# Will this change to a Trainium2 kernel pass its check?

The kernel runs 3 model parts in a row (gte, moonl, ernie) on the 8 cores of one Trainium2 chip. It is written with Tile and Bass and kept as a source tree under src/, which a build step joins into one file. The check builds it, runs it in the instruction-level simulator with the race detector on, and compares the outputs with a reference. The source before the change passes.

## The change

~~~diff
--- a/src/common/exchange.py
+++ b/src/common/exchange.py
@@ -1,12 +1,11 @@
 ALL = [list(range(8))]
-def send(tc, pieces, out):
-    with tc.collective(replica_groups=ALL, shared_outs=[out], sems=1) as cc:
-        total = 0
-        for dst, src, form, pattern in pieces:
-            total += cc.remote_dma_broadcast_einops(dst, src, remote_sem=cc.sems[0], **{form: pattern})
-        cc.wait_inc(cc.sems[0], total, acquire=[out])
-def gather(tc, out, mine):
-    send(tc, [(out, mine, "repeat", "R p f -> S p R f")], out)
-def scatter(tc, out, mine):
-    send(tc, [(out, mine, "rearrange", "R p S f -> S p R f")], out)
+def opened(tc, landing, sems):
+    return tc.collective(replica_groups=ALL, shared_outs=landing, sems=sems)
+def send(cc, sem, out, mine, form, pattern):
+    n = cc.remote_dma_broadcast_einops(out, mine, remote_sem=cc.sems[sem], **{form: pattern})
+    cc.wait_inc(cc.sems[sem], n, acquire=[out])
+def gather(cc, sem, out, mine):
+    send(cc, sem, out, mine, "repeat", "R p f -> S p R f")
+def scatter(cc, sem, out, mine):
+    send(cc, sem, out, mine, "rearrange", "R p S f -> S p R f")
 
--- a/src/schedule.py
+++ b/src/schedule.py
@@ -25,8 +25,12 @@
 def run(tc, ins, outs):
     nc = tc.nc
     a, s = Arena(nc), sems.alloc(tc)
-    c, g = consts.place(a), gte_plan.place(a)
-    y0_dram = nc.dram_tensor("y0_gathered", [8, 80, 768], BF)
+    c, g, m, e = consts.place(a), gte_plan.place(a), moonl_plan.place(a), ernie_plan.place(a)
+    y0_dram, y1_dram = nc.dram_tensor("y0_gathered", [8, 80, 768], BF), nc.dram_tensor("y1_gathered", [8, 64, 1024], BF)
+    landing = [t[:] for t in (*g.mix, g.x1_all, g.y_all, y0_dram, m.h_all, m.lk_all, m.mix, m.h2_all, m.y_all, y1_dram, e.x_all, e.z_all, e.y_all)]
+    with tc.manual_schedule(), exchange.opened(tc, landing, 14) as cc:
+        program(tc, nc, ins, outs, cc, a, s, c, g, m, e, y0_dram, y1_dram)
+def program(tc, nc, ins, outs, cc, a, s, c, g, m, e, y0_dram, y1_dram):
     pid = nc.sync.partition_id()
     gte_rows.run(tc, nc, c, g, a, s, ins, nc.vector.partition_id())
     consts.build(nc, c)
@@ -34,59 +38,56 @@
     gte_mix.load_weights(nc, g, ins)
     gte_ffn.load_weights(nc, g, ins)
     gte_project.run(tc, nc, c, g, a, s)
+    moonl_load.load_weights(nc, m, ins)
+    moonl_load.load_ffn_weights(nc, m, ins)
+    ernie_load.load_angles(nc, e, ins)
     consts.vector_columns(nc, c, a.bank_bf(7))
     gte_attend.run(nc, c, g, a)
-    exchange.send(tc, [(g.mix[i][:], g.mix_send[i][:], "rearrange", "R p S i -> S p R i") for i in range(1)], g.mix[0][:])
-    exchange.send(tc, [(g.mix[1][:], g.mix_send[1][:], "rearrange", "R p S i -> S p R i")], g.mix[1][:])
+    for i in range(2):
+        exchange.scatter(cc, i, g.mix[i][:], g.mix_send[i][:])
     gte_mix.run(nc, c, g, a)
-    exchange.gather(tc, g.x1_all[:], g.x1[:].rearrange("p m r -> p (m r)"))
+    exchange.gather(cc, 2, g.x1_all[:], g.x1[:].rearrange("p m r -> p (m r)"))
+    moonl_load.load_mix_weights(nc, m, ins)
+    moonl_load.load_angles(nc, m, ins, pid)
     gte_ffn.run(nc, g, a)
-    exchange.scatter(tc, g.y_all[:], g.y_send[:])
-    gte_finish.run(nc, c, g, a)
-    gte_finish.rows(nc, c, g, a)
-    exchange.send(tc, [(y0_dram[:], g.y0_rows[:], "repeat", "R p f -> S R p f")], y0_dram[:])
-    gte_finish.store(nc, y0_dram, outs[0])
-    m = moonl_plan.place(a)
-    y1_dram = nc.dram_tensor("y1_gathered", [8, 64, 1024], BF)
-    moonl_load.load_angles(nc, m, ins, pid)
-    moonl_load.load_weights(nc, m, ins)
-    moonl_load.load_mix_weights(nc, m, ins)
-    moonl_load.load_ffn_weights(nc, m, ins)
+    exchange.scatter(cc, 3, g.y_all[:], g.y_send[:])
     moonl_load.pack(nc, m)
     moonl_load.spread_angles(nc, m)
     moonl_load.turn_angles(nc, c, m, a)
     nc.gpsimd.memset(m.lk[:], 0.0)
+    gte_finish.run(nc, c, g, a)
     moonl_enter.normed(nc, c, m, a, g.y0)
-    exchange.gather(tc, m.h_all[:], m.h[:].rearrange("p k i -> p (k i)"))
+    exchange.gather(cc, 4, m.h_all[:], m.h[:].rearrange("p k i -> p (k i)"))
     moonl_enter.latents(nc, c, m, a)
-    exchange.send(tc, [(m.lk_all[:].rearrange("p k (r i) -> p k r i", r=8), m.lk[:], "repeat", "R p k i -> S p k R i")], m.lk_all[:])
+    exchange.send(cc, 5, m.lk_all[:].rearrange("p k (r i) -> p k r i", r=8), m.lk[:], "repeat", "R p k i -> S p k R i")
+    gte_finish.rows(nc, c, g, a)
+    exchange.send(cc, 6, y0_dram[:], g.y0_rows[:], "repeat", "R p f -> S R p f")
+    ernie_load.load_weights(nc, e, ins)
+    ernie_load.load_ffn_weights(nc, e, ins)
     moonl_project.run(nc, m, a)
     moonl_attend.run(nc, c, m, a)
-    exchange.scatter(tc, m.mix[:], m.mix_send[:])
-    moonl_mix.run(nc, c, m, a, g.y0)
-    exchange.gather(tc, m.h2_all[:], m.h2[:].rearrange("p k i -> p (k i)"))
-    moonl_ffn.run(nc, m, a)
-    exchange.scatter(tc, m.y_all[:], m.y_send[:])
-    moonl_finish.run(nc, c, m, a)
-    moonl_finish.rows(nc, c, m, a)
-    exchange.send(tc, [(y1_dram[:], m.y1_rows[:], "repeat", "R p f -> S R p f")], y1_dram[:])
-    nc.sync.dma_start(out=outs[1][:].rearrange("(r p) f -> r p f", r=8), in_=y1_dram[:])
-    e = ernie_plan.place(a)
-    ernie_load.load_angles(nc, e, ins)
-    ernie_load.load_weights(nc, e, ins)
-    ernie_load.load_ffn_weights(nc, e, ins)
+    exchange.scatter(cc, 7, m.mix[:], m.mix_send[:])
+    gte_finish.store(nc, y0_dram, outs[0])
     ernie_load.load_values(nc, e, ins)
     ernie_load.build_turn(nc, c, e, a.bank_bf(7))
+    moonl_mix.run(nc, c, m, a, g.y0)
+    exchange.gather(cc, 8, m.h2_all[:], m.h2[:].rearrange("p k i -> p (k i)"))
+    moonl_ffn.run(nc, m, a)
+    exchange.scatter(cc, 9, m.y_all[:], m.y_send[:])
     ernie_load.turn_keys(nc, c, e, a, ins)
+    moonl_finish.run(nc, c, m, a)
     ernie_enter.slices(nc, e, m.y1)
-    exchange.scatter(tc, e.x_all[:], e.x_send[:])
+    exchange.scatter(cc, 10, e.x_all[:], e.x_send[:])
+    moonl_finish.rows(nc, c, m, a)
     ernie_enter.normed(nc, c, e, a)
     ernie_enter.project(nc, c, e, a)
+    exchange.send(cc, 11, y1_dram[:], m.y1_rows[:], "repeat", "R p f -> S R p f")
     ernie_attend.run(nc, c, e, a)
     ernie_mix.part(nc, c, e, a)
-    exchange.gather(tc, e.z_all[:], e.z_part[:])
+    exchange.gather(cc, 12, e.z_all[:], e.z_part[:])
+    nc.sync.dma_start(out=outs[1][:].rearrange("(r p) f -> r p f", r=8), in_=y1_dram[:])
     ernie_mix.normed(nc, c, e, a)
     ernie_ffn.run(nc, e, a)
-    exchange.gather(tc, e.y_all[:], e.y_part[:])
+    exchange.gather(cc, 13, e.y_all[:], e.y_part[:])
     ernie_finish.run(nc, c, e, a, outs[2])
 
~~~

## Review

The change opens one collective with 14 semaphores and a manual schedule around the whole program. How does the unchanged src/schedule.py order the stages and which names does it import?

~~~text
$ cat -n src/schedule.py | sed -n '1,60p'
1	from src.common import consts, exchange, sems
2	from src.common.arena import BF, Arena
3	from src.ernie import attend as ernie_attend
4	from src.ernie import enter as ernie_enter
5	from src.ernie import ffn as ernie_ffn
6	from src.ernie import finish as ernie_finish
7	from src.ernie import load as ernie_load
8	from src.ernie import mix as ernie_mix
9	from src.ernie import plan as ernie_plan
10	from src.gte import attend as gte_attend
11	from src.gte import ffn as gte_ffn
12	from src.gte import finish as gte_finish
13	from src.gte import mix as gte_mix
14	from src.gte import plan as gte_plan
15	from src.gte import project as gte_project
16	from src.gte import rows as gte_rows
17	from src.moonl import attend as moonl_attend
18	from src.moonl import enter as moonl_enter
19	from src.moonl import ffn as moonl_ffn
20	from src.moonl import finish as moonl_finish
21	from src.moonl import load as moonl_load
22	from src.moonl import mix as moonl_mix
23	from src.moonl import plan as moonl_plan
24	from src.moonl import project as moonl_project
25	def run(tc, ins, outs):
26	    nc = tc.nc
27	    a, s = Arena(nc), sems.alloc(tc)
28	    c, g = consts.place(a), gte_plan.place(a)
29	    y0_dram = nc.dram_tensor("y0_gathered", [8, 80, 768], BF)
30	    pid = nc.sync.partition_id()
31	    gte_rows.run(tc, nc, c, g, a, s, ins, nc.vector.partition_id())
32	    consts.build(nc, c)
33	    consts.load_vectors(nc, c, ins)
34	    gte_mix.load_weights(nc, g, ins)
35	    gte_ffn.load_weights(nc, g, ins)
36	    gte_project.run(tc, nc, c, g, a, s)
37	    consts.vector_columns(nc, c, a.bank_bf(7))
38	    gte_attend.run(nc, c, g, a)
39	    exchange.send(tc, [(g.mix[i][:], g.mix_send[i][:], "rearrange", "R p S i -> S p R i") for i in range(1)], g.mix[0][:])
40	    exchange.send(tc, [(g.mix[1][:], g.mix_send[1][:], "rearrange", "R p S i -> S p R i")], g.mix[1][:])
41	    gte_mix.run(nc, c, g, a)
42	    exchange.gather(tc, g.x1_all[:], g.x1[:].rearrange("p m r -> p (m r)"))
43	    gte_ffn.run(nc, g, a)
44	    exchange.scatter(tc, g.y_all[:], g.y_send[:])
45	    gte_finish.run(nc, c, g, a)
46	    gte_finish.rows(nc, c, g, a)
47	    exchange.send(tc, [(y0_dram[:], g.y0_rows[:], "repeat", "R p f -> S R p f")], y0_dram[:])
48	    gte_finish.store(nc, y0_dram, outs[0])
49	    m = moonl_plan.place(a)
50	    y1_dram = nc.dram_tensor("y1_gathered", [8, 64, 1024], BF)
51	    moonl_load.load_angles(nc, m, ins, pid)
52	    moonl_load.load_weights(nc, m, ins)
53	    moonl_load.load_mix_weights(nc, m, ins)
54	    moonl_load.load_ffn_weights(nc, m, ins)
55	    moonl_load.pack(nc, m)
56	    moonl_load.spread_angles(nc, m)
57	    moonl_load.turn_angles(nc, c, m, a)
58	    nc.gpsimd.memset(m.lk[:], 0.0)
59	    moonl_enter.normed(nc, c, m, a, g.y0)
60	    exchange.gather(tc, m.h_all[:], m.h[:].rearrange("p k i -> p (k i)"))
~~~

Lines 25 to 60 gave the old order as far as the gather of m.h_all, and lines 9, 14 and 23 import the three plan files. Hazards to name: shared arena bytes, semaphore counts, and engine order. Where does src/gte/plan.py place each tensor?

~~~text
$ cat -n src/gte/plan.py | sed -n '1,47p'
1	from types import SimpleNamespace
2	from src.common.arena import BF, F32
3	def place(a):
4	    p = SimpleNamespace()
5	    p.wq = a.at("w0", 0, "gte_wq", [128, 6, 384])
6	    p.wk = a.at("w0", 4608, "gte_wk", [128, 6, 384])
7	    p.wv = a.at("w0", 9216, "gte_wv", [128, 6, 192])
8	    p.wo_a = a.at("w0", 11520, "gte_wo_a", [128, 4, 768])
9	    p.wo_b = a.at("w0", 17664, "gte_wo_b", [64, 4, 768])
10	    p.gate = a.at("w0", 23808, "gte_gate", [128, 6, 384])
11	    p.up = a.at("w0", 28416, "gte_up", [128, 6, 384])
12	    p.down = a.at("w0", 33024, "gte_down", [128, 3, 768])
13	    p.rows = a.at("kv", 0, "gte_rows", [128, 5, 768])
14	    p.cs = a.at("kv", 7680, "gte_cs", [128, 2, 5, 32])
15	    p.cs4 = a.at("kv", 8320, "gte_cs4", [128, 2, 5, 128])
16	    p.xt = a.at("kv", 10880, "gte_xt", [128, 6, 640])
17	    p.xq = a.at("kv", 18560, "gte_xq", [128, 6, 320])
18	    p.cst = a.at("kv", 22400, "gte_cst", [128, 2, 640])
19	    p.csq = a.at("kv", 24960, "gte_csq", [128, 2, 320])
20	    p.qt = a.at("kv", 26240, "gte_qt", [128, 2, 320])
21	    p.kt = a.at("kv", 27520, "gte_kt", [128, 2, 640])
22	    p.va = a.at("kv", 30080, "gte_va", [128, 5, 3, 128])
23	    p.t = [a.at("kv", 33920 + 1280 * i, f"gte_t{i}", [128, 320], F32) for i in range(4)]
24	    p.brow = a.at("kv", 39040, "gte_brow", [1, 2, 384])
25	    p.bv = a.at("kv", 40576, "gte_bv", [1, 192])
26	    p.bcol = a.at("kv", 40960, "gte_bcol", [128, 6], F32)
27	    p.xown = a.at("kv", 40992, "gte_xown", [128, 6, 80])
28	    p.pt = [a.at("act", 3200 * i, f"gte_pt{i}", [128, 5, 320]) for i in range(3)]
29	    p.diag = [a.at("act", 17792 + 640 * i, f"gte_diag{i}", [128, 320]) for i in range(3)]
30	    p.negm = a.at("act", 19712, "gte_negm", [128, 16], F32)
31	    p.rec = a.at("act", 19776, "gte_rec", [64, 320], F32)
32	    p.mix_send = [a.at("act", 21056, "gte_mix_send0", [128, 8, 40]), a.at("act", 21696, "gte_mix_send1", [64, 8, 40])]
33	    p.mix = [a.at("rx", 27648, "gte_mix0", [128, 8, 40]), a.at("rx", 28288, "gte_mix1", [64, 8, 40])]
34	    p.zb = a.at("act", 22336, "gte_zb", [128, 6, 80])
35	    p.c = a.at("act", 23296, "gte_c", [128, 6, 80], F32)
36	    p.sq = a.at("act", 25216, "gte_sq", [128, 6, 80])
37	    p.r = a.at("act", 26176, "gte_r", [128, 80], F32)
38	    p.n = a.at("act", 26496, "gte_n", [128, 6, 80], F32)
39	    p.x1 = a.at("act", 28416, "gte_x1", [128, 6, 80])
40	    p.y0 = a.at("act", 29376, "gte_y0", [128, 6, 80])
41	    p.y0_rows = a.at("act", 30336, "gte_y0_rows", [80, 768])
42	    p.x1_all = a.at("rx", 0, "gte_x1_all", [128, 8, 480])
43	    p.act = [a.at("act", 31872 + 1280 * i, f"gte_act{i}", [128, 320], F32) for i in range(2)]
44	    p.hid = a.at("act", 34432, "gte_hid", [128, 3, 640])
45	    p.y_send = a.at("act", 0, "gte_y_send", [128, 8, 480])
46	    p.y_all = a.at("rx", 8192, "gte_y_all", [128, 8, 480])
47	    return p
~~~

The GTE plan places weights in w0, rows and keys in kv, mix0 and mix1 at rx 27648 and 28288, x1_all at rx 0, y_all at rx 8192, and further tensors in act. Which of these bytes does src/moonl/plan.py also use?

~~~text
$ cat -n src/moonl/plan.py | sed -n '1,48p'
1	from types import SimpleNamespace
2	from src.common.arena import BF, F32
3	def place(a):
4	    p = SimpleNamespace()
5	    p.wq = a.at("w1", 0, "moonl_wq", [128, 8, 192])
6	    p.wq4 = a.at("w1", 3072, "moonl_wq4", [128, 8, 256])
7	    p.wkv = a.at("w1", 7168, "moonl_wkv", [128, 8, 320])
8	    p.lift = a.at("w1", 12288, "moonl_lift", [128, 2, 256])
9	    p.lift4 = a.at("w1", 13312, "moonl_lift4", [128, 2, 256])
10	    p.gate = a.at("w1", 16384, "moonl_gate", [128, 8, 352])
11	    p.up = a.at("w1", 22016, "moonl_up", [128, 8, 352])
12	    p.down = a.at("w1", 27648, "moonl_down", [128, 3, 1024])
13	    p.wo = a.at("w0", 0, "moonl_wo", [128, 8, 1024])
14	    p.cs = a.at("act", 35840, "moonl_cs", [128, 2, 4, 16])
15	    p.cs8 = a.at("act", 36096, "moonl_cs8", [128, 2, 4, 128])
16	    p.cos = a.at("act", 38144, "moonl_cos", [128, 512])
17	    p.sin = a.at("act", 39168, "moonl_sin", [128, 512])
18	    p.own_cs = a.at("act", 40192, "moonl_own_cs", [64, 2, 16])
19	    p.own_cs4 = a.at("act", 40256, "moonl_own_cs4", [64, 2, 64])
20	    p.own_cos = a.at("act", 40512, "moonl_own_cos", [64, 64])
21	    p.own_sin = a.at("act", 40640, "moonl_own_sin", [64, 64])
22	    p.sq = a.at("act", 22336, "moonl_sq", [128, 8, 64])
23	    p.r = a.at("act", 23360, "moonl_r", [128, 64], F32)
24	    p.h = a.at("act", 23616, "moonl_h", [128, 8, 64])
25	    p.lk = a.at("act", 24640, "moonl_lk", [128, 3, 64])
26	    p.kt_own = [a.at("act", 25024 + 256 * i, f"moonl_kt_own{i}", [32, 64], F32) for i in range(2)]
27	    p.h_all = a.at("rx", 16384, "moonl_h_all", [128, 8, 512])
28	    p.lk_all = a.at("rx", 24576, "moonl_lk_all", [128, 3, 512])
29	    p.qt = [a.at("act", 1024 * h, f"moonl_qt{h}", [96, 512]) for h in range(2)]
30	    p.kt = [a.at("act", 2048 + 1024 * h, f"moonl_kt{h}", [96, 512]) for h in range(2)]
31	    p.t = [a.at("act", 4096 + 2048 * i, f"moonl_t{i}", [64, 512], F32) for i in range(2)]
32	    p.va = a.at("act", 8192, "moonl_va", [128, 4, 2, 128])
33	    p.pt = [a.at("act", 10240 + 2560 * h, f"moonl_pt{h}", [128, 1280]) for h in range(2)]
34	    p.diag = [a.at("act", 15360 + 1024 * h, f"moonl_diag{h}", [128, 512]) for h in range(2)]
35	    p.negm = a.at("act", 17408, "moonl_negm", [128, 8], F32)
36	    p.rec = a.at("act", 17440, "moonl_rec", [64, 512], F32)
37	    p.mix_send = a.at("act", 19488, "moonl_mix_send", [128, 8, 64])
38	    p.mix = a.at("rx", 27648, "moonl_mix", [128, 8, 64])
39	    p.z = a.at("act", 25536, "moonl_z", [128, 8, 64], F32)
40	    p.h2 = a.at("act", 27584, "moonl_h2", [128, 8, 64])
41	    p.h2_all = a.at("rx", 0, "moonl_h2_all", [128, 8, 512])
42	    p.act = [a.at("act", 28608 + 2048 * i, f"moonl_act{i}", [128, 512], F32) for i in range(2)]
43	    p.hid = a.at("act", 32704, "moonl_hid", [128, 3, 512])
44	    p.y_send = a.at("act", 0, "moonl_y_send", [128, 8, 512])
45	    p.y_all = a.at("rx", 8192, "moonl_y_all", [128, 8, 512])
46	    p.y1 = a.at("act", 20512, "moonl_y1", [128, 8, 64])
47	    p.y1_rows = a.at("act", 40768, "moonl_y1_rows", [64, 1024])
48	    return p
~~~

The MoonL plan shares bytes with GTE: moonl_cs at act 35840 lies inside gte_hid, which runs from 34432 for 3840 bytes; moonl_wo lies over gte_wq to gte_wo_a; moonl_mix over gte_mix0 and gte_mix1. Which tensors of load_angles are filled where in src/moonl/load.py?

~~~text
$ cat -n src/moonl/load.py | sed -n '1,44p'
1	from concourse import bass, mybir
2	OP = mybir.AluOpType
3	def load_angles(nc, p, ins, pid):
4	    for i, name in enumerate(("moonl_cos", "moonl_sin")):
5	        nc.sync.dma_start(out=p.cs[:, i], in_=ins[name][:].rearrange("(t p) e -> p t e", p=128))
6	        nc.sync.dma_start(out=p.own_cs[:, i, :], in_=ins[name][bass.ds(pid * 64, 64), :])
7	def load_weights(nc, p, ins):
8	    by_rows = lambda name: ins[name][:].rearrange("(c p) n -> p c n", p=128)
9	    nc.sync.dma_start(out=p.wkv[:, :, 0:288], in_=by_rows("moonl_w_kv"))
10	    nc.sync.dma_start(out=p.wq[:], in_=by_rows("moonl_w_q"))
11	    nc.sync.dma_start(out=p.lift[:], in_=by_rows("moonl_w_lift"))
12	def load_ffn_weights(nc, p, ins):
13	    for w, name in ((p.gate, "gate"), (p.up, "up")):
14	        nc.sync.dma_start(out=w[:], in_=ins["moonl_w_" + name][:].rearrange("(c p) n -> p c n", p=128))
15	    down = ins["moonl_w_down"]
16	    nc.sync.dma_start(out=p.down[:, 0:2, :], in_=down[0:256, :].rearrange("(c p) n -> p c n", p=128))
17	    nc.sync.dma_start(out=p.down[0:96, 2, :], in_=down[256:352, :])
18	def load_mix_weights(nc, p, ins):
19	    nc.sync.dma_start(out=p.wo[:], in_=ins["moonl_w_o"][:].rearrange("(c p) n -> p c n", p=128))
20	def pack(nc, p):
21	    q = p.wq[:].rearrange("p c (h e) -> p c h e", h=2)
22	    nc.gpsimd.tensor_copy(p.wq4[:, :, 0:128].rearrange("p c (h e) -> p c h e", h=2), q[:, :, :, 0:64])
23	    nc.gpsimd.tensor_copy(p.wq4[:, :, 128:192].rearrange("p c (h e) -> p c h e", h=2), q[:, :, :, 64:96])
24	    for side in range(2):
25	        out = p.wq4[:, :, 192:256].rearrange("p c (h s e) -> p c h s e", h=2, s=2)[:, :, :, side, :]
26	        nc.gpsimd.tensor_copy(out, q[:, :, :, 80 - 16 * side : 96 - 16 * side])
27	        nc.gpsimd.tensor_copy(p.wkv[:, :, 288 + 16 * side : 304 + 16 * side], p.wkv[:, :, 272 - 16 * side : 288 - 16 * side])
28	    lift = p.lift[:].rearrange("p c (h s e) -> p c h s e", h=2, s=2)
29	    for s in range(2):
30	        nc.gpsimd.tensor_copy(p.lift4[:, :, 128 * s : 128 * s + 128].rearrange("p c (h e) -> p c h e", h=2), lift[:, :, :, s, :])
31	def spread_angles(nc, p):
32	    for cs, out, n in ((p.cs, p.cs8, 8), (p.own_cs, p.own_cs4, 4)):
33	        q = out[:].rearrange("p i t (q e) -> p i t q e", q=n) if n == 8 else out[:].rearrange("p i (q e) -> p i q e", q=n)
34	        for k in range(n):
35	            nc.gpsimd.tensor_copy(q[:, 0, ..., k, :], cs[:, 0])
36	            nc.gpsimd.tensor_scalar(q[:, 1, ..., k, :], cs[:, 1], (-1.0, 1.0)[k % 2], None, OP.mult)
37	def turn_angles(nc, c, p, a):
38	    for i, (out, own) in enumerate(((p.cos, p.own_cos), (p.sin, p.own_sin))):
39	        bank = a.bank_bf(6 + i)
40	        for t in range(4):
41	            nc.tensor.transpose(bank[:, 128 * t : 128 * t + 128], p.cs8[:, i, t, :], c.ident[:])
42	        nc.tensor.transpose(bank[0:64, 512:576], p.own_cs4[:, i, :], c.ident[0:64, 0:64])
43	        nc.vector.tensor_copy(out[:], bank[:, 0:512])
44	        nc.vector.tensor_copy(own[:], bank[0:64, 512:576])
~~~

Lines 5 and 6 of src/moonl/load.py fill moonl_cs and own_cs by sync DMA, and lines 32 to 36 read them on gpsimd. In the changed order gte_ffn.run stands between these two. Which bytes of gte_hid does src/gte/ffn.py write?

~~~text
$ cat -n src/gte/ffn.py | sed -n '1,27p'
1	from concourse import mybir
2	OP, ACT = mybir.AluOpType, mybir.ActivationFunctionType
3	def load_weights(nc, p, ins):
4	    nc.sync.dma_start(out=p.gate[:], in_=ins["gte_w_gate"][:].rearrange("(c p) n -> p c n", p=128))
5	    nc.sync.dma_start(out=p.up[:], in_=ins["gte_w_up"][:].rearrange("(c p) n -> p c n", p=128))
6	    nc.sync.dma_start(out=p.down[:], in_=ins["gte_w_down"][:].rearrange("(c p) n -> p c n", p=128))
7	def run(nc, p, a):
8	    x = p.x1_all[:].rearrange("p r (k i) -> p r k i", k=6)
9	    for f in range(3):
10	        for n in range(2):
11	            gate, up = a.bank(2 * (n % 2))[:, 0:320], a.bank(2 * (n % 2) + 1)[:, 0:320]
12	            for out, w in ((gate, p.gate), (up, p.up)):
13	                for k in range(6):
14	                    nc.tensor.matmul(out, w[:, k, 128 * f : 128 * f + 128], x[:, 4 * n : 4 * n + 4, k, :], start=k == 0, stop=k == 5)
15	            nc.scalar.activation(p.act[n][:], gate, ACT.Gelu_apprx_tanh)
16	            nc.vector.tensor_tensor(p.hid[:, f, 320 * n : 320 * n + 320], p.act[n][:], up, OP.mult)
17	    y = p.y_send[:].rearrange("p s (m i) -> p s m i", m=6)
18	    for m in range(6):
19	        for n in range(2):
20	            out = a.bank(4 + (2 * m + n) % 4)[:, 0:320]
21	            for f in range(3):
22	                nc.tensor.matmul(out, p.down[:, f, 128 * m : 128 * m + 128], p.hid[:, f, 320 * n : 320 * n + 320], start=f == 0, stop=f == 2)
23	            to, src = y[:, 4 * n : 4 * n + 4, m, :], out.rearrange("p (s i) -> p s i", s=4)
24	            if n:
25	                nc.scalar.copy(to, src)
26	            else:
27	                nc.vector.tensor_copy(to, src)
~~~

Line 16 of src/gte/ffn.py writes gte_hid for f from 0 to 2 and n from 0 to 1; f=1 with n=0 covers act 34432+1280=35712 up to 35712+640=36352, which contains moonl_cs at 35840 to 36096. Where does src/ernie/plan.py place its tensors?

~~~text
$ cat -n src/ernie/plan.py | sed -n '1,46p'
1	from types import SimpleNamespace
2	from src.common.arena import BF, F32
3	def place(a):
4	    p = SimpleNamespace()
5	    p.wq = a.at("w0", 16384, "ernie_wq", [128, 8, 1024])
6	    p.wk = a.at("w0", 32768, "ernie_wk", [128, 8, 128])
7	    p.wv = a.at("w0", 34816, "ernie_wv", [128, 8, 128])
8	    p.wo = a.at("w1", 0, "ernie_wo", [128, 8, 1024])
9	    p.gate = a.at("w2", 0, "ernie_gate", [128, 8, 384])
10	    p.up = a.at("w2", 6144, "ernie_up", [128, 8, 384])
11	    p.down = a.at("w2", 12288, "ernie_down", [128, 3, 1024])
12	    p.v = a.at("kv", 0, "ernie_v", [128, 6, 11, 128])
13	    p.kt = a.at("kv", 16896, "ernie_kt", [128, 6, 1408])
14	    p.k = [a.at("kv", 33792 + 2816 * i, f"ernie_k{i}", [128, 11, 128]) for i in range(3)]
15	    p.x_send = a.at("act", 8192, "ernie_x_send", [128, 8, 48])
16	    p.x_all = a.at("rx", 16384, "ernie_x_all", [128, 8, 48])
17	    p.sq = a.at("act", 8960, "ernie_sq", [128, 8, 24])
18	    p.r = a.at("act", 9344, "ernie_r", [128, 24], F32)
19	    p.h = a.at("act", 9440, "ernie_h", [128, 8, 6])
20	    p.qk = a.at("act", 9536, "ernie_qk", [128, 54])
21	    p.qkr = a.at("act", 9664, "ernie_qkr", [128, 54])
22	    p.vn = a.at("act", 9792, "ernie_vn", [128, 6], F32)
23	    p.top = a.at("act", 9824, "ernie_top", [128, 48])
24	    p.negm = a.at("act", 9920, "ernie_negm", [48, 1], F32)
25	    p.diag = a.at("act", 9952, "ernie_diag", [48, 48])
26	    p.pt = a.at("act", 10048, "ernie_pt", [128, 6, 11, 8])
27	    p.pn = a.at("act", 11104, "ernie_pn", [128, 48], F32)
28	    p.tot = a.at("act", 11296, "ernie_tot", [128, 48], F32)
29	    p.o = a.at("act", 11488, "ernie_o", [128, 48], F32)
30	    p.mix = a.at("act", 11680, "ernie_mix", [128, 48])
31	    p.z_part = a.at("act", 11776, "ernie_z_part", [128, 48], F32)
32	    p.z_all = a.at("rx", 17408, "ernie_z_all", [128, 8, 48], F32)
33	    p.z = a.at("act", 11968, "ernie_z", [128, 8, 24], F32)
34	    p.h2 = a.at("act", 12736, "ernie_h2", [128, 8, 24])
35	    p.act = a.at("act", 13120, "ernie_act", [128, 72], F32)
36	    p.hid = a.at("act", 13408, "ernie_hid", [128, 3, 24])
37	    p.y_part = a.at("act", 13568, "ernie_y_part", [128, 192], F32)
38	    p.y_all = a.at("rx", 19456, "ernie_y_all", [128, 8, 192], F32)
39	    p.y = a.at("act", 14336, "ernie_y", [128, 192], F32)
40	    p.y2 = a.at("act", 15104, "ernie_y2", [128, 8, 24])
41	    p.y2_rows = a.at("act", 42816, "ernie_y2_rows", [24, 1024])
42	    p.cs = a.at("const", 2720, "ernie_cs", [2, 64])
43	    p.cs2 = a.at("const", 2848, "ernie_cs2", [2, 128])
44	    p.cols = a.at("const", 3104, "ernie_cols", [128, 2], F32)
45	    p.turn_a = a.at("const", 3136, "ernie_turn_a", [128, 128])
46	    return p
~~~

The Ernie plan puts ernie_wo at w1 0, over moonl_wq, wq4, wkv, lift and lift4, and ernie_wq at w0 16384; the change issues ernie_load.load_weights before moonl_project.run. Which weights does each function of src/ernie/load.py load?

~~~text
$ cat -n src/ernie/load.py | sed -n '1,34p'
1	from concourse import mybir
2	OP = mybir.AluOpType
3	def load_angles(nc, p, ins):
4	    nc.sync.dma_start(out=p.cs[0:1, :], in_=ins["ernie_cos"][:])
5	    nc.sync.dma_start(out=p.cs[1:2, :], in_=ins["ernie_sin"][:])
6	def build_turn(nc, c, p, bank_bf):
7	    pairs = p.cs2[:].rearrange("p (i two) -> p i two", two=2)
8	    for side in range(2):
9	        nc.gpsimd.tensor_copy(pairs[:, :, side], p.cs[:])
10	    nc.tensor.transpose(bank_bf[:, 0:2], p.cs2[:], c.ident[0:2, 0:2])
11	    nc.vector.tensor_copy(p.cols[:], bank_bf[:, 0:2])
12	    nc.gpsimd.tensor_scalar(p.turn_a[:], c.swap_signed[:], p.cols[:, 1:2], None, OP.mult)
13	    nc.gpsimd.tensor_scalar(c.turn[:], c.ident[:], p.cols[:, 0:1], None, OP.mult)
14	    nc.gpsimd.tensor_tensor(c.turn[:], c.turn[:], p.turn_a[:], OP.add)
15	def load_weights(nc, p, ins):
16	    for w, name in ((p.wq, "q"), (p.wk, "k"), (p.wv, "v"), (p.wo, "o")):
17	        nc.sync.dma_start(out=w[:], in_=ins["ernie_w_" + name][:].rearrange("(c p) n -> p c n", p=128))
18	def load_ffn_weights(nc, p, ins):
19	    for w, name in ((p.gate, "gate"), (p.up, "up"), (p.down, "down")):
20	        nc.sync.dma_start(out=w[:], in_=ins["ernie_w_" + name][:].rearrange("(c p) n -> p c n", p=128))
21	def load_values(nc, p, ins):
22	    for u in range(6):
23	        nc.sync.dma_start(out=p.v[:, u], in_=ins["ernie_v_past"][u, 0].rearrange("(p j) e -> p j e", p=128))
24	def turn_keys(nc, c, p, a, ins):
25	    for u in range(6):
26	        k = p.k[u % 3]
27	        nc.sync.dma_start(out=k[:], in_=ins["ernie_k_past"][u, 0].rearrange("(p j) e -> p j e", p=128))
28	        both = a.pair[u % 2][:].bitcast(p.k[0].dtype)
29	        for j in range(11):
30	            nc.tensor.transpose(both[:, 128 * j : 128 * j + 128], k[:, j, :], c.ident[:])
31	        if u % 2:
32	            nc.scalar.copy(p.kt[:, u, :], both[:, 0:1408])
33	        else:
34	            nc.vector.tensor_copy(p.kt[:, u, :], both[:, 0:1408])
~~~

Lines 16 and 17 of src/ernie/load.py load ernie_wo at w1 0 in load_weights, so its 8*1024*2=16384 bytes would be written before moonl_project.run. Which moonl weights does src/moonl/project.py read, and on which engines?

~~~text
$ cat -n src/moonl/project.py | sed -n '1,34p'
1	from concourse import mybir
2	OP = mybir.AluOpType
3	def queries(nc, p, a):
4	    h = p.h_all[:].rearrange("p r (k i) -> p r k i", k=8)
5	    plain, turned = a.bank(0), a.bank(1)
6	    for m, out in enumerate((plain, turned)):
7	        for k in range(8):
8	            nc.tensor.matmul(out, p.wq4[:, k, 128 * m : 128 * m + 128], h[:, :, k, :], start=k == 0, stop=k == 7)
9	    for head in range(2):
10	        nc.scalar.copy(p.qt[head][0:64, :], plain[64 * head : 64 * head + 64])
11	    nc.vector.tensor_tensor(p.t[0][:], turned[0:64], p.cos[0:64, :], OP.mult)
12	    nc.vector.tensor_tensor(p.t[1][:], turned[64:128], p.sin[64:128, :], OP.mult)
13	    for head in range(2):
14	        half = slice(32 * head, 32 * head + 32)
15	        nc.vector.tensor_tensor(p.qt[head][64:96, :], p.t[0][half, :], p.t[1][half, :], OP.add)
16	def keys(nc, p, a):
17	    lat = p.lk_all
18	    out = a.bank(2)
19	    for k in range(2):
20	        nc.tensor.matmul(out, p.lift4[:, k, 0:128], lat[:, k, :], start=k == 0, stop=k == 1)
21	    for head in range(2):
22	        nc.scalar.copy(p.kt[head][0:64, :], out[64 * head : 64 * head + 64])
23	        nc.vector.tensor_copy(p.kt[head][64:96, :], lat[0:32, 2, :])
24	def values(nc, p, a):
25	    bank = a.bank(3).rearrange("p (j n) -> p j n", j=4)
26	    for j in range(4):
27	        for k in range(2):
28	            nc.tensor.matmul(bank[:, j, :], p.lk_all[:, k, 128 * j : 128 * j + 128], p.lift4[:, k, 128:256], start=k == 0, stop=k == 1)
29	    nc.scalar.copy(p.va[:, :, :, 0:64], bank.rearrange("p j (h e) -> p j h e", h=2))
30	def run(nc, p, a):
31	    nc.gpsimd.memset(p.va[:, :, :, 64:128], 1.0)
32	    queries(nc, p, a)
33	    keys(nc, p, a)
34	    values(nc, p, a)
~~~

Lines 8, 20 and 28 of src/moonl/project.py read moonl_wq4 and moonl_lift4 on nc.tensor, inside the bytes ernie_wo would take. Do the docs say how overlapping placements are treated?

~~~text
$ grep -rnE 'manual_schedule|overlap|alloc_sbuf_tensor_at|stale|another tensor|uninit|poison' docs
(library or docs, not printed)
~~~

The search pointed, among other lines, to line 154 of docs/trainium-docs/programming-models/02-tile.md, on tensors that alloc_sbuf_tensor_at placed on shared bytes. What does that page say about ordering such aliases?

~~~text
$ cat -n docs/trainium-docs/programming-models/02-tile.md | sed -n '84,162p'
(library or docs, not printed)
~~~

Line 154 of that page, among the points on sections with `done=`, says that two tensors which alloc_sbuf_tensor_at placed on shared bytes under different names count as aliases (not one with a self-built SBTensorHandle), and that outside a section's body and at its edges Tile orders accesses to them as if they overlapped in one tensor. So the two overwrites are likely ordered and no race. Does lib/concourse say that the simulator reports a read of bytes last written through another tensor?

~~~text
$ grep -rnE 'overwritten by|different tensor|another tensor|other tensor|stale read|last writ|uninitiali[sz]ed|unwritten|clobber' lib/concourse
(library or docs, not printed)
~~~

The search pointed to line 461 of lib/concourse/bass_interp_rust.pyi, on a setting that decides whether a read is held to bytes that its own tensor wrote last. Under what setting does the simulator demand that?

~~~text
$ cat -n lib/concourse/bass_interp_rust.pyi | sed -n '425,490p'
(library or docs, not printed)
~~~

Lines 461 to 463 of bass_interp_rust.pyi say that, by default, reading unwritten bytes or bytes last written through another tensor raises. Two overwrites of moved tensors are settled by printed offsets. Does the check stop at such a read?

## Verdict

1. The change places the three models together, opens one collective with 14 slots, fixes the written order, and moves loads ahead of earlier models' work. Before, those moved MoonL and Ernie steps followed the previous model's last step.
2. moonl_cs (moonl/plan.py 14) is act 35840 to 36096. gte_hid starts at 34432; its f=1, n=0 write (gte/ffn.py 16) covers 34432+1280=35712 to 35712+640=36352. load_angles now precedes gte_ffn.run, and spread_angles (moonl/load.py 35, 36) reads moonl_cs after it. This likely fires.
3. ernie_wo covers w1 0 to 16384 (ernie/plan.py 8). load_weights now precedes moonl_project.run, which reads wq4 at 3072 and lift4 at 13312 (moonl/project.py 8, 20, 28). This likely fires.
4. 02-tile.md 154: outside section bodies and at their edges, Tile orders accesses to tensors that alloc_sbuf_tensor_at placed on shared bytes under different names (self-built handles apart), so these are likely ordered overwrites, not races.
5. bass_interp_rust.pyi 461 to 463: reading another tensor's bytes raises by default. The angles come first in written order.
6. Counts: each exchange has its own slot, 0 to 13. Open: the 14 slots, and cross-core reuse of rx, which looks likely ordered by the data exchanged. The overwrites weigh most.

Forecast: bad read.

## The check

~~~text
tile_stack_gte_moonl_ernie.py: 34 modules, 1034 lines
E   concourse.bass_interp.WorkerFailure: Worker process crashed during simulation: 1 (exit code 1), 2 (exit code 1), 3 (exit code 1), 4 (exit code 1), 5 (exit code 1), 6 (exit code 1), 7 (exit code 1), 8 (exit code 1)
E   Worker 1 raised RuntimeError: Attempt to read data for sbuf tensor timed_kernel/moonl_cs_168 (id: 81) accessed memory that's potentially conflicting with
E     - timed_kernel/gte_hid_156 (debug: Some(OpDebugInfo(OpDebugInfoData { op_name: None, tensorizer_id: None, filename: Some("tile_stack_gte_moonl_ernie.py"), lineno: Some(27), bass_funcname: Some("common_arena__Arena.at"), kernel_name: Some("test_tile_stack_gte_moonl_ernie:timed_kernel"), 
E    [len(self.mem_ids) = 164]
E   caused by RuntimeError: in instruction I-924: OpDebugInfo(OpDebugInfoData { op_name: None, tensorizer_id: None, filename: Some("tile_stack_gte_moonl_ernie.py"), lineno: Some(822), bass_funcname: Some("moonl_load__spread_angles"), kernel_name: Some("test_tile_stack_gte_moonl_ernie:timed_kernel"), 
E   (The other workers' errors are in this exception's `raised`, and on stderr.)
1 failed
~~~

## Finding the cause

The run stopped in spread_angles reading moonl_cs where gte_hid had written, so the answer of the check is the first overwrite. ernie_load.load_angles also moved ahead of consts.vector_columns, and ernie_cs lies in the const region at 2720. Does src/common/consts.py place anything there?

~~~text
$ cat -n src/common/consts.py | sed -n '1,55p'
1	from types import SimpleNamespace
2	from concourse import mybir
3	from src.common.arena import BF, F32
4	OP = mybir.AluOpType
5	NEG = -1e30
6	VECTORS = [
7	    ("gte_g_a", 6, 768**0.5), ("gte_g_m", 6, 768**0.5), ("gte_b_a", 6, 1.0), ("gte_b_m", 6, 1.0), ("moonl_g_c", 2, 16.0),
8	    ("moonl_g_a", 8, 32.0), ("moonl_g_m", 8, 32.0), ("ernie_g_a", 8, 32.0), ("ernie_g_m", 8, 32.0),
9	]
10	ROWS = 58
11	def place(a):
12	    return SimpleNamespace(
13	        ident=a.at("const", 0, "ident", [128, 128]),
14	        ones=a.at("const", 256, "ones", [128, 128]),
15	        mask=a.at("const", 512, "mask", [128, 128]),
16	        mask_t=a.at("const", 768, "mask_t", [128, 128]),
17	        half=a.at("const", 1024, "half", [128, 128]),
18	        swap_signed=a.at("const", 1280, "swap_signed", [128, 128]),
19	        turn=a.at("const", 1536, "turn", [128, 128]),
20	        rows=a.at("const", 1792, "vec_rows", [ROWS, 128]),
21	        cols=a.at("const", 2048, "vec_cols", [128, ROWS], F32),
22	        zeros=a.at("const", 2304, "zeros", [128, 128]),
23	        eps_gte=a.at("const", 2624, "eps_gte", [128, 1], F32),
24	        eps_wide=a.at("const", 2656, "eps_wide", [128, 1], F32),
25	        eps_latent=a.at("const", 2688, "eps_latent", [128, 1], F32),
26	    )
27	def load_vectors(nc, c, ins):
28	    row = 0
29	    for name, n, _ in VECTORS:
30	        nc.sync.dma_start(out=c.rows[row : row + n, :], in_=ins[name][:].rearrange("(c p) -> c p", p=128))
31	        row += n
32	def build(nc, c):
33	    nc.gpsimd.memset(c.zeros[:], 0.0)
34	    for t, value in ((c.eps_gte, 768 * 1e-5), (c.eps_wide, 1024 * 1e-6), (c.eps_latent, 256 * 1e-6)):
35	        nc.gpsimd.memset(t[:], value)
36	    pick = dict(pattern=[[-1, 128]], base=0, channel_multiplier=1)
37	    nc.gpsimd.affine_select(c.mask[:], c.zeros[:], compare_op=OP.is_ge, fill=NEG, **pick)
38	    nc.gpsimd.affine_select(c.mask_t[:], c.zeros[:], compare_op=OP.is_ge, fill=NEG, pattern=[[1, 128]], base=0, channel_multiplier=-1)
39	    nc.gpsimd.tensor_scalar(c.half[:], c.ident[:], 0.5, None, OP.mult)
40	    pairs, swapped = (t[:].rearrange("p (i two) -> p i two", two=2) for t in (c.ident, c.swap_signed))
41	    nc.gpsimd.tensor_scalar(swapped[:, :, 0], pairs[:, :, 1], -1.0, None, OP.mult)
42	    nc.gpsimd.tensor_copy(swapped[:, :, 1], pairs[:, :, 0])
43	def vector_columns(nc, c, bank_bf):
44	    nc.tensor.transpose(bank_bf[:, 0:ROWS], c.rows[:], c.ident[0:ROWS, 0:ROWS])
45	    row = 0
46	    for _, n, scale in VECTORS:
47	        nc.vector.tensor_scalar(c.cols[:, row : row + n], bank_bf[:, row : row + n], scale, None, OP.mult)
48	        row += n
49	def columns(c, name):
50	    row = 0
51	    for other, n, _ in VECTORS:
52	        if other == name:
53	            return c.cols[:, row : row + n]
54	        row += n
55	    raise KeyError(name)
~~~

The last tensor that consts.py places, eps_latent, takes 2688 to 2692, so ernie_cs at 2720 shares none of those bytes. For the second overwrite, which lines of src/ use moonl's wq, wq4, wkv, lift or lift4, or c.turn?

~~~text
$ grep -rnE '\bp\.(wq4?|wkv|lift4?)\b|c\.turn\b' src
src/gte/project.py:7:        w, x = (p.wk, p.xt) if what == "k" else (p.wq, p.xq)
src/gte/project.py:56:        done[(s.pe[0], 9)] = whole(p.wk, p.wq, p.xt, p.xq, *a.pair)
src/gte/rows.py:9:    w = [(p.wk[:, :, 0:192], stream.by_rows(ins["gte_w_k"][:])), (p.wq[:, :, 0:192], stream.by_rows(ins["gte_w_q"][:]))]
src/gte/rows.py:14:TENSORS = lambda p: [p.rows] * 5 + [p.cs] * 2 + [p.wk, p.wq, p.brow, p.brow, p.bv, p.wv]
src/gte/rows.py:62:    packed, cols, order = s.dve[1], a.bank(7), ((BIAS, p.brow[:]), (WK, p.wk[:]), (WQ, p.wq[:]))
src/gte/rows.py:99:        done[(s.dve[1], 16)] = whole(p.wk, p.wq, p.brow, p.bcol, p.xq, p.csq, p.xown, p.xt, p.cst, *a.pair)
src/gte/plan.py:5:    p.wq = a.at("w0", 0, "gte_wq", [128, 6, 384])
src/ernie/plan.py:5:    p.wq = a.at("w0", 16384, "ernie_wq", [128, 8, 1024])
src/ernie/enter.py:16:        w = p.wq[:, :, 128 * m : 128 * m + 128] if m < 8 else (p.wk, p.wv)[m - 8][:]
src/ernie/enter.py:22:    nc.tensor.matmul(turned, c.turn[:], p.qk[:], start=True, stop=True)
src/ernie/load.py:13:    nc.gpsimd.tensor_scalar(c.turn[:], c.ident[:], p.cols[:, 0:1], None, OP.mult)
src/ernie/load.py:14:    nc.gpsimd.tensor_tensor(c.turn[:], c.turn[:], p.turn_a[:], OP.add)
src/ernie/load.py:16:    for w, name in ((p.wq, "q"), (p.wk, "k"), (p.wv, "v"), (p.wo, "o")):
src/moonl/project.py:8:            nc.tensor.matmul(out, p.wq4[:, k, 128 * m : 128 * m + 128], h[:, :, k, :], start=k == 0, stop=k == 7)
src/moonl/project.py:20:        nc.tensor.matmul(out, p.lift4[:, k, 0:128], lat[:, k, :], start=k == 0, stop=k == 1)
src/moonl/project.py:28:            nc.tensor.matmul(bank[:, j, :], p.lk_all[:, k, 128 * j : 128 * j + 128], p.lift4[:, k, 128:256], start=k == 0, stop=k == 1)
src/moonl/plan.py:5:    p.wq = a.at("w1", 0, "moonl_wq", [128, 8, 192])
src/moonl/plan.py:6:    p.wq4 = a.at("w1", 3072, "moonl_wq4", [128, 8, 256])
src/moonl/plan.py:7:    p.wkv = a.at("w1", 7168, "moonl_wkv", [128, 8, 320])
src/moonl/plan.py:8:    p.lift = a.at("w1", 12288, "moonl_lift", [128, 2, 256])
src/moonl/plan.py:9:    p.lift4 = a.at("w1", 13312, "moonl_lift4", [128, 2, 256])
src/moonl/enter.py:17:            nc.tensor.matmul(down[0 : hi - lo, m, :], p.wkv[:, k, lo:hi], p.h[:, k, :], start=k == 0, stop=k == 7)
src/moonl/load.py:9:    nc.sync.dma_start(out=p.wkv[:, :, 0:288], in_=by_rows("moonl_w_kv"))
src/moonl/load.py:10:    nc.sync.dma_start(out=p.wq[:], in_=by_rows("moonl_w_q"))
src/moonl/load.py:11:    nc.sync.dma_start(out=p.lift[:], in_=by_rows("moonl_w_lift"))
src/moonl/load.py:21:    q = p.wq[:].rearrange("p c (h e) -> p c h e", h=2)
src/moonl/load.py:22:    nc.gpsimd.tensor_copy(p.wq4[:, :, 0:128].rearrange("p c (h e) -> p c h e", h=2), q[:, :, :, 0:64])
src/moonl/load.py:23:    nc.gpsimd.tensor_copy(p.wq4[:, :, 128:192].rearrange("p c (h e) -> p c h e", h=2), q[:, :, :, 64:96])
src/moonl/load.py:25:        out = p.wq4[:, :, 192:256].rearrange("p c (h s e) -> p c h s e", h=2, s=2)[:, :, :, side, :]
src/moonl/load.py:27:        nc.gpsimd.tensor_copy(p.wkv[:, :, 288 + 16 * side : 304 + 16 * side], p.wkv[:, :, 272 - 16 * side : 288 - 16 * side])
src/moonl/load.py:28:    lift = p.lift[:].rearrange("p c (h s e) -> p c h s e", h=2, s=2)
src/moonl/load.py:30:        nc.gpsimd.tensor_copy(p.lift4[:, :, 128 * s : 128 * s + 128].rearrange("p c (h e) -> p c h e", h=2), lift[:, :, :, s, :])
~~~

The lines show that the readers of wq4 and lift4 lie in moonl_project, and that wq, wkv and lift are read in moonl/load.py and moonl/enter.py, so ernie_wo may follow moonl_project.run. Does the kernel pass with the three overwrites removed and the early angle load kept?

The message names moonl_cs read in spread_angles while its bytes were gte_hid's. The change moved moonl_load.load_angles ahead of gte_ffn.run, but left spread_angles behind it. moonl_cs lies at act 35840 to 36096, and line 16 of src/gte/ffn.py writes gte_hid over 35712 to 36352 for f=1, n=0, so the angles were overwritten after loading and before reading. The same kind of move made two more overwrites that would likely fire next: the memset of moonl_lk (24640 to 25024) ahead of gte_finish.run, which writes gte_c (23296 to 25216), and ernie_load.load_weights, whose ernie_wo (w1 0 to 16384) lands on wq4 and lift4 before moonl_project.run reads them.

~~~diff
--- a/src/moonl/plan.py
+++ b/src/moonl/plan.py
@@ -11,7 +11,7 @@
     p.up = a.at("w1", 22016, "moonl_up", [128, 8, 352])
     p.down = a.at("w1", 27648, "moonl_down", [128, 3, 1024])
     p.wo = a.at("w0", 0, "moonl_wo", [128, 8, 1024])
-    p.cs = a.at("act", 35840, "moonl_cs", [128, 2, 4, 16])
+    p.cs = a.at("act", 44864, "moonl_cs", [128, 2, 4, 16])
     p.cs8 = a.at("act", 36096, "moonl_cs8", [128, 2, 4, 128])
     p.cos = a.at("act", 38144, "moonl_cos", [128, 512])
     p.sin = a.at("act", 39168, "moonl_sin", [128, 512])
--- a/src/schedule.py
+++ b/src/schedule.py
@@ -54,17 +54,17 @@
     moonl_load.pack(nc, m)
     moonl_load.spread_angles(nc, m)
     moonl_load.turn_angles(nc, c, m, a)
+    gte_finish.run(nc, c, g, a)
     nc.gpsimd.memset(m.lk[:], 0.0)
-    gte_finish.run(nc, c, g, a)
     moonl_enter.normed(nc, c, m, a, g.y0)
     exchange.gather(cc, 4, m.h_all[:], m.h[:].rearrange("p k i -> p (k i)"))
     moonl_enter.latents(nc, c, m, a)
     exchange.send(cc, 5, m.lk_all[:].rearrange("p k (r i) -> p k r i", r=8), m.lk[:], "repeat", "R p k i -> S p k R i")
     gte_finish.rows(nc, c, g, a)
     exchange.send(cc, 6, y0_dram[:], g.y0_rows[:], "repeat", "R p f -> S R p f")
-    ernie_load.load_weights(nc, e, ins)
     ernie_load.load_ffn_weights(nc, e, ins)
     moonl_project.run(nc, m, a)
+    ernie_load.load_weights(nc, e, ins)
     moonl_attend.run(nc, c, m, a)
     exchange.scatter(cc, 7, m.mix[:], m.mix_send[:])
     gte_finish.store(nc, y0_dram, outs[0])
~~~

The kernel likely passes: moonl_cs at act 44864 to 45120 is clear of gte_hid and of ernie_y2_rows, which ends at 44864, the zeros of moonl_lk are written after gte_c, and ernie_wo lands after the reads of wq4 and lift4. The slot cap no longer counts as open, since the build got past it.

~~~text
tile_stack_gte_moonl_ernie.py: 34 modules, 1034 lines
Relative error of output 0 in the simulator: 3.593e-03
Relative error of output 1 in the simulator: 6.306e-03
Relative error of output 2 in the simulator: 8.143e-03
1 passed
~~~

The fix was run again with one part left out at a time (lines of the changed kernel):
- src/moonl/plan.py:14: needed; without it: E   concourse.bass_interp.WorkerFailure: Worker process crashed during simulation: 1 (exit code 1), 2 (exit code 1), 3 (exit code 1), 4 (exit code 1), 5 (exit code 1), 6 (exit code 1), 7 (exit code 1)
- src/schedule.py:57: needed; without it: E   concourse.bass_interp.WorkerFailure: Worker process crashed during simulation: 1 (exit code 1), 2 (exit code 1), 3 (exit code 1), 4 (exit code 1), 5 (exit code 1), 6 (exit code 1), 7 (exit code 1)
- src/schedule.py:58: needed; without it: E   concourse.bass_interp.WorkerFailure: Worker process crashed during simulation: 1 (exit code 1), 2 (exit code 1), 3 (exit code 1), 4 (exit code 1), 5 (exit code 1), 6 (exit code 1), 7 (exit code 1)
- src/schedule.py:65: needed; without it: E   concourse.bass_interp.WorkerFailure: Worker process crashed during simulation: 1 (exit code 1), 2 (exit code 1), 5 (exit code 1), 6 (exit code 1)
- src/schedule.py:68: needed; without it: E   concourse.bass_interp.WorkerFailure: Worker process crashed during simulation: 1 (exit code 1), 2 (exit code 1), 3 (exit code 1), 4 (exit code 1), 6 (exit code 1), 7 (exit code 1), 8 (exit code 1)

## Why

The change issues moonl_load.load_angles before gte_ffn.run but leaves spread_angles after it. In src/moonl/plan.py moonl_cs lay at act 35840 to 36096, and line 16 of src/gte/ffn.py writes gte_hid over 35712 to 36352 for f=1, n=0. The failing run bears this out: it stopped in spread_angles, on a read of moonl_cs in conflict with gte_hid. By the printed offsets moonl_lk also shares bytes with gte_c, and ernie_wo with wq4 and lift4. The patch for all three passed. Each part left out crashed workers, but those shortened outputs name no tile, and each schedule part left out drops or doubles a step, so the runs do not isolate the latter two.

In the failing order gte_hid was written over moonl_cs between its load and its read; in both passing versions it was not.

Read before the verdict: src/schedule.py:1-60, src/gte/plan.py:1-47, src/moonl/plan.py:1-48, src/moonl/load.py:1-44, src/gte/ffn.py:1-27, src/ernie/plan.py:1-46, src/ernie/load.py:1-34, src/moonl/project.py:1-34, docs/trainium-docs/programming-models/02-tile.md:84-162, lib/concourse/bass_interp_rust.pyi:425-490.
